# Will this change to a Trainium2 kernel pass its check?

The kernel runs 3 model parts in a row (lintf, moonenc, read2) on the 8 cores of one Trainium2 chip. It is written with Tile and Bass and kept as a source tree under src/, which a build step joins into one file. The check builds it, runs it in the instruction-level simulator with the race detector on, and compares the outputs with a reference. The source before the change passes.

## The change

~~~diff
--- a/src/common/stream.py
+++ b/src/common/stream.py
@@ -4,16 +4,17 @@
     def __init__(self, k):
         self.k = k
         self.ring = [k.tc.alloc_semaphore(f"load{r}") for r in range(RING)]
-    def run(self, name, first, loads, pace=0):
+    def run(self, name, first, loads, pace=0, queues=1):
         k, done = self.k, {}
         with k.tc.tile_critical(name=name, done=done):
             if pace:
                 k.nc.sync.wait_ge(k.pace, pace)
             for n, (tensor, dst, src) in enumerate(loads):
                 slot, turn = (first + n) % RING, n // RING
+                queue = (k.nc.sync, k.nc.scalar)[n % queues]
                 if turn:
-                    k.nc.sync.wait_ge(self.ring[slot], 16 * turn)
-                k.nc.sync.dma_start(out=dst, in_=src).then_inc(self.ring[slot], 16)
+                    queue.wait_ge(self.ring[slot], 16 * turn)
+                queue.dma_start(out=dst, in_=src).then_inc(self.ring[slot], 16)
                 done[(self.ring[slot], 16 * turn + 16)] = [tensor]
             whole(done)
         return first + len(loads)
--- a/src/lintf/fold.py
+++ b/src/lintf/fold.py
@@ -4,14 +4,14 @@
 def weights(k, t, n):
     engine, event = (k.nc.scalar, k.e2) if n < 4 else (k.nc.vector, k.e3)
     gain = constants.column(k, "lintf_g_a")
-    flips.gain_out(engine, t.w_g[:, n], t.w_qkv[:, n], gain[:, n:n + 1]).then_inc(event, 1)
+    flips.gain_out(engine, t.w_g[:, :, n, :], t.w_qkv[:, :, n, :], gain[:, n:n + 1]).then_inc(event, 1)
 def sums(k, t):
     nc = k.nc
     for j in range(2):
         for n in range(KT):
-            nc.tensor.matmul(k.banks[7][:, j:j + 1], t.w_qkv[:, n, j, :], k.const.early[:, 8 + n:9 + n], start=n == 0, stop=n == KT - 1)
+            nc.tensor.matmul(k.banks[7][:, j:j + 1], t.w_qkv[:, j, n, :], k.const.early[:, 8 + n:9 + n], start=n == 0, stop=n == KT - 1)
     for n in range(KT):
-        put = nc.tensor.matmul(k.banks[6][:1, :128], k.const.early[:, 8 + n:9 + n], t.w_qkv[:, n, 2, :], start=n == 0, stop=n == KT - 1)
+        put = nc.tensor.matmul(k.banks[6][:1, :128], k.const.early[:, 8 + n:9 + n], t.w_qkv[:, 2, n, :], start=n == 0, stop=n == KT - 1)
     put.then_inc(k.e1, 1)
 def biases(k, t):
     nc, c = k.nc, k.const
--- a/src/lintf/layer.py
+++ b/src/lintf/layer.py
@@ -8,10 +8,11 @@
         gain = exchange.scatter(cc, 0, t.mixA[:], t.mixT[:].rearrange("p s i a -> p s (i a)"), "R p S t -> S p R t")
         exchange.arrived(cc, 0, gain, t.mixA)
 def project_and_share(k, t):
-    with exchange.open_(k, 1, t.h2A) as cc:
+    with exchange.open_(k, 2, *t.h2A) as cc:
         outproj.run(k, t)
-        gain = exchange.gather(cc, 0, t.h2A[:], t.h2T[:], "R p k t -> S p R k t")
-        exchange.arrived(cc, 0, gain, t.h2A)
+        gains = [exchange.gather(cc, c, t.h2A[c][:], t.h2T[c][:], "R p k t -> S p R k t") for c in range(2)]
+        for c in range(2):
+            exchange.arrived(cc, c, gains[c], t.h2A[c])
 def expand_and_share(k, t):
     with exchange.open_(k, 1, t.part) as cc:
         mlp.run(k, t)
--- a/src/lintf/mlp.py
+++ b/src/lintf/mlp.py
@@ -1,53 +1,57 @@
 from src.common import constants
 from src.common.core import Act, whole
 from src.lintf.config import KT, TILES
-def up(k, t, n):
+HALF = KT // 2
+def up(k, t, n, piece):
     c, m = n // 4, n % 4
-    if n >= 4:
-        k.nc.tensor.wait_ge(k.mm_a, n - 3)
-    out = k.banks[n % 4][:, :384].rearrange("p (r t) -> p r t", r=4)
-    for kk in range(KT):
-        put = k.nc.tensor.matmul(out, t.w_up[:, kk, m * 128:m * 128 + 128], t.h2A[:, 4 * c:4 * c + 4, kk, :], start=kk == 0, stop=kk == KT - 1)
-    put.then_inc(k.mm, 1)
-    if n == 0:
-        k.nc.tensor.nop().then_inc(k.pace, 1)
+    out = k.banks[n][:, :384].rearrange("p (r t) -> p r t", r=4)
+    for kk in range(HALF):
+        put = k.nc.tensor.matmul(out, t.w_up[:, HALF * piece + kk, m * 128:m * 128 + 128], t.h2A[piece][:, 4 * c:4 * c + 4, kk, :],
+                                 start=piece + kk == 0, stop=HALF * piece + kk == KT - 1)
+    if piece:
+        put.then_inc(k.mm, 1)
 def gelu(k, t, n):
     c, m = n // 4, n % 4
     k.nc.scalar.wait_ge(k.mm, n + 1)
-    src = k.banks[n % 4][:, :384].rearrange("p (r i a) -> p r i a", r=4, i=TILES)
+    src = k.banks[n][:, :384].rearrange("p (r i a) -> p r i a", r=4, i=TILES)
     dst = t.hidT[:, m, :, 64 * c:64 * c + 64].rearrange("p i (r a) -> p r i a", r=4)
     bias = constants.column(k, "lintf_b_mup")
     k.nc.scalar.activation(dst, src, Act.Gelu_apprx_tanh, bias=bias[:, m:m + 1]).then_inc(k.mm_a, 1)
 def down(k, t, n):
     i, c = n // 2, n % 2
-    if n >= 4:
+    if n < 4:
+        k.nc.tensor.wait_ge(k.mm_a, 8)
+    else:
         k.nc.tensor.wait_ge((k.pv_a, k.pv_d)[c], i - 1)
     for kk in range(4):
-        put = k.nc.tensor.matmul(k.banks[4 + n % 4][:], t.hidT[:, kk, i, :], t.w_dn[:, kk, 512 * c:512 * c + 512], start=kk == 0, stop=kk == 3)
+        put = k.nc.tensor.matmul(k.banks[n % 4][:], t.hidT[:, kk, i, :], t.w_dn[:, kk, 512 * c:512 * c + 512], start=kk == 0, stop=kk == 3)
     put.then_inc(k.pv, 1)
 def keep(k, t, n):
     i, c = n // 2, n % 2
     engine, event = ((k.nc.scalar, k.pv_a), (k.nc.vector, k.pv_d))[c]
     engine.wait_ge(k.pv, n + 1)
     copy = engine.tensor_copy if c else engine.copy
-    copy(t.yp[i][:, 512 * c:512 * c + 512], k.banks[4 + n % 4][:]).then_inc(event, 1)
+    copy(t.yp[i][:, 512 * c:512 * c + 512], k.banks[n % 4][:]).then_inc(event, 1)
 def run(k, t):
     done, b = {}, k.banks
     with k.tc.tile_critical(name="lintf_mlp", done=done):
-        for n in range(8):
-            up(k, t, n)
-            gelu(k, t, n)
-        k.nc.tensor.wait_ge(k.mm_a, 8)
+        for piece in range(2):
+            for n in range(8):
+                up(k, t, n, piece)
+                if piece:
+                    gelu(k, t, n)
+            if not piece:
+                k.nc.tensor.nop().then_inc(k.pace, 1)
         for n in range(2 * TILES):
             down(k, t, n)
             keep(k, t, n)
-        done[(k.mm, 8)] = [t.h2A, t.w_up, *b[:4]]
-        done[(k.mm_a, 8)] = [t.hidT, k.const.cols, *b[:4]]
-        done[(k.pv, 12)] = [t.hidT, t.w_dn, *b[4:]]
+        done[(k.mm, 8)] = [*t.h2A, t.w_up, *b]
+        done[(k.mm_a, 8)] = [t.hidT, k.const.cols, *b]
+        done[(k.pv, 12)] = [t.hidT, t.w_dn, *b[:4]]
         for i in range(TILES):
             done[(k.pv_a, i + 1)] = [t.yp[i]]
             done[(k.pv_d, i + 1)] = [t.yp[i]]
-        done[(k.pv_a, 6)] += [b[4], b[6]]
-        done[(k.pv_d, 6)] += [b[5], b[7]]
+        done[(k.pv_a, 6)] += [b[0], b[2]]
+        done[(k.pv_d, 6)] += [b[1], b[3]]
         whole(done)
 
--- a/src/lintf/outproj.py
+++ b/src/lintf/outproj.py
@@ -38,7 +38,7 @@
     nc.vector.wait_ge(k.flip, 2)
     for g, engine in enumerate((nc.scalar, nc.vector)):
         for n in range(4 * g, 4 * g + 4):
-            put = flips.gain_out(engine, t.h2T[:, n, :], k.half(FLIP_BANKS[g])[:, (n - 4 * g) * OWN:(n - 4 * g + 1) * OWN],
+            put = flips.gain_out(engine, t.h2T[g][:, n - 4 * g, :], k.half(FLIP_BANKS[g])[:, (n - 4 * g) * OWN:(n - 4 * g + 1) * OWN],
                                  gain[:, n:n + 1], bias[:, n:n + 1])
         put.then_inc((k.flip_a, k.flip_d)[g], 1)
 def run(k, t):
@@ -54,7 +54,7 @@
         done[(k.mm_d, 2)] = [t.xr, t.res, b[0], b[1]]
         done[(k.e0, 1)] = [t.res, t.h2, k.norm.root, k.norm.shift]
         done[(k.flip, 2)] = [t.h2, c.ident, b[2], b[3]]
-        done[(k.flip_a, 1)] = [t.h2T, c.late_f, b[2]]
-        done[(k.flip_d, 1)] = [t.h2T, c.late_f, b[3]]
+        done[(k.flip_a, 1)] = [t.h2T[0], c.late_f, b[2]]
+        done[(k.flip_d, 1)] = [t.h2T[1], c.late_f, b[3]]
         whole(done)
 
--- a/src/lintf/plan.py
+++ b/src/lintf/plan.py
@@ -4,16 +4,16 @@
     t = k.arena.place_all("lintf", [
         *((f"x{i}", "table", 2048 * i, (128, 1024), BF) for i in range(6)),
         ("hT", "table", 12288, (128, 8, 768), BF),
-        ("w_qkv", "table", 24576, (128, 8, 3, 128), BF),
+        ("w_qkv", "table", 24576, (128, 3, 8, 128), BF),
         ("h", "table", 30720, (128, 3, 1024), BF),
         ("elu", "table", 36864, (128, 4, 384), F32),
-        ("w_g", "table", 43008, (128, 8, 3, 128), BF),
+        ("w_g", "table", 43008, (128, 3, 8, 128), BF),
         ("row", "table", 49152, (1, 1, 128), F32),
         ("rows", "table", 49664, (1, 2, 128), BF),
         ("w_o", "flip", 0, (128, 8, 1024), BF),
         ("w_up", "flip", 16384, (128, 8, 512), BF),
         ("w_dn", "flip", 24576, (128, 4, 1024), BF),
-        ("h2A", "flip", 32768, (128, 8, 8, 96), BF),
+        *((f"h2A{c}", "flip", 32768 + 6144 * c, (128, 8, 4, 96), BF) for c in range(2)),
         ("hidT", "flip", 45056, (128, 4, 6, 128), BF),
         ("qT", "flip", 51200, (128, 768), BF),
         ("kT", "flip", 52736, (128, 768), BF),
@@ -25,26 +25,28 @@
         ("mixT", "live", 15392, (128, 8, 6, 16), BF),
         ("mixA", "live", 16928, (128, 8, 96), BF),
         ("res", "live", 18464, (96, 1024), F32),
-        ("h2T", "live", 22560, (128, 8, 96), BF),
+        *((f"h2T{c}", "live", 22560 + 768 * c, (128, 4, 96), BF) for c in range(2)),
         ("xr", "live", 24096, (96, 1024), BF),
         ("h2", "live", 26144, (96, 1024), BF),
         ("y0", "flip", 16384, (96, 1024), BF),
     ])
     t.x = [getattr(t, f"x{i}") for i in range(6)]
+    t.h2A, t.h2T = [t.h2A0, t.h2A1], [t.h2T0, t.h2T1]
     t.yp = [getattr(t, f"yp{i}") for i in range(6)]
     return t
 def first_loads(t, ins):
     x = ins["lintf_x"]
     loads = [(t.x[i], t.x[i][:], x[128 * i:128 * i + 128, :]) for i in range(6)]
     for j, n in enumerate(("w_q", "w_k", "w_v")):
-        loads.append((t.w_qkv, t.w_qkv[:, :, j, :], ins["lintf_" + n].rearrange("(p k) n -> p k n", p=128)))
+        loads.append((t.w_qkv, t.w_qkv[:, j], ins["lintf_" + n].rearrange("(p k) n -> p k n", p=128)))
     return loads
-def later_loads(k, t, ins, pid):
+def later_loads(t, ins):
     loads = []
     for w, n, order, parts in ((t.w_o, "w_o", "(k p)", 4), (t.w_up, "w_mup", "(p k)", 2), (t.w_dn, "w_mdown", "(k p)", 2)):
         src = ins["lintf_" + n].rearrange(f"{order} n -> p k n", p=128)
         step = src.shape[1] // parts
         loads += [(w, w[:, c * step:(c + 1) * step, :], src[:, c * step:(c + 1) * step, :]) for c in range(parts)]
-    own = [(t.xr, t.xr[16 * i:16 * i + 16, :], ins["lintf_x"][bass.ds(pid * 16 + 128 * i, 16), :]) for i in range(6)]
-    return own + loads
+    return loads
+def own_loads(t, ins, pid):
+    return [(t.xr, t.xr[16 * i:16 * i + 16, :], ins["lintf_x"][bass.ds(pid * 16 + 128 * i, 16), :]) for i in range(6)]
 
--- a/src/lintf/qkv.py
+++ b/src/lintf/qkv.py
@@ -8,7 +8,7 @@
 def project(k, t, c, which):
     ps = k.banks[BANKS[c][which]]
     for n in range(KT):
-        put = k.nc.tensor.matmul(ps[:, :384], t.w_g[:, n, which, :], t.hT[:, n, c * 384:c * 384 + 384], start=n == 0, stop=n == KT - 1)
+        put = k.nc.tensor.matmul(ps[:, :384], t.w_g[:, which, n, :], t.hT[:, n, c * 384:c * 384 + 384], start=n == 0, stop=n == KT - 1)
     put.then_inc(k.mm, 1)
 def values(k, t, c):
     nc, ps = k.nc, k.banks[BANKS[c][2]]
@@ -16,7 +16,7 @@
     for i in range(3):
         out, at = ps[:, i * 128:i * 128 + 128], (3 * c + i) * 128
         for n in range(KT):
-            nc.tensor.matmul(out, t.hT[:, n, at:at + 128], t.w_g[:, n, 2, :], start=n == 0, stop=False)
+            nc.tensor.matmul(out, t.hT[:, n, at:at + 128], t.w_g[:, 2, n, :], start=n == 0, stop=False)
         for j in range(2):
             put = nc.tensor.matmul(out, k.const.ones[:1, :], t.rows[:, j, :], start=False, stop=j == 1)
     put.then_inc(k.val, 1)
--- a/src/moonenc/attend.py
+++ b/src/moonenc/attend.py
@@ -2,8 +2,8 @@
 from src.common.core import whole
 from src.moonenc import mlp, outproj, scores, weigh
 from src.moonenc.plan import weight
-def run(k, t, l):
-    done = {}
+def attention(k, t, l):
+    done, b = {}, k.banks
     with k.tc.tile_critical(name=f"moon_attend{l}", done=done):
         tensor(k, t)
         for p in range(4):
@@ -16,38 +16,43 @@
             for u in range(4):
                 weigh.exp(k, t, 4 * p + u)
         weigh.divide(k, t)
+        done[(k.score, 16)] = [t.qT, t.kA, b[0], b[1], b[2]]
+        done[(k.score_d, 16)] = [t.mx, b[0], b[1], b[2]]
+        done[(k.low, 4)] = [t.mx, t.hd_q]
+        done[(k.flip, 4)] = [t.hd_q, k.const.ident, b[7]]
+        done[(k.flip_a, 4)] = [t.qM, b[7]]
+        done[(k.e0, 4)] = [t.kA, t.kB]
+        done[(k.mm, 16)] = [t.kB, t.qM, b[3], b[4], b[5]]
+        done[(k.exp, 16)] = [t.pT, b[3], b[4], b[5]]
+        done[(k.pv, 4)] = [t.pT, t.vA, b[6]]
+        done[(k.pv_d, 1)] = [t.mix, t.inv, b[6]]
+        whole(done)
+def tensor(k, t):
+    for n in range(7):
+        scores.multiply(k, t, n)
+    for p in range(4):
+        scores.flip(k, t, p)
+        if p < 3:
+            scores.multiply(k, t, 4 * p + 7)
+        if p >= 1:
+            weigh.values(k, t, p - 1)
+        for u in range(4):
+            weigh.multiply(k, t, 4 * p + u)
+            if p < 2 and u < 3:
+                scores.multiply(k, t, 4 * p + 8 + u)
+    weigh.values(k, t, 3)
+def tail(k, t, l):
+    done, c, b = {}, k.const, k.banks
+    with k.tc.tile_critical(name=f"moon_tail{l}", done=done):
         outproj.run(k, t, l)
         mlp.run(k, t, l)
-        finish(k, t, l, done)
+        norms.finish(k, done, 1, t.x)
+        done[(k.flip, 4)] = [t.h, t.mix, c.ident, b[5], b[7]]
+        done[(k.flip_a, 2)] = [t.mT, t.hT, c.late_f, b[7]]
+        done[(k.flip_d, 2)] = [t.mT, t.hT, c.late_f, b[5]]
+        done[(k.mm, 1)] = [t.mT, weight(t, "w_o", l)]
+        done[(k.mm, 5)] = [t.hT, t.gT, weight(t, "w_up", l), weight(t, "w_dn", l), weight(t, "b_dn", l), c.ones, *b[:5]]
+        done[(k.mm_a, 3)] = [t.gT, b[1], b[2], b[3]]
+        done[(k.mm_d, 2)] = [t.x, b[0], b[4]]
         whole(done)
-def tensor(k, t):
-    for p in range(5):
-        if p < 4:
-            for u in range(4):
-                scores.multiply(k, t, 4 * p + u)
-        if p >= 1:
-            scores.flip(k, t, p - 1)
-        if p >= 2:
-            weigh.values(k, t, p - 2)
-        if p >= 1:
-            for u in range(4):
-                weigh.multiply(k, t, 4 * (p - 1) + u)
-    weigh.values(k, t, 3)
-def finish(k, t, l, done):
-    c, b = k.const, k.banks
-    norms.finish(k, done, 1, t.x)
-    done[(k.score, 16)] = [t.qT, t.kA, b[0], b[1], b[2]]
-    done[(k.score_d, 16)] = [t.mx, b[0], b[1], b[2]]
-    done[(k.low, 4)] = [t.mx, t.hd_q]
-    done[(k.flip, 8)] = [t.hd_q, t.h, t.mix, c.ident, b[5], b[7]]
-    done[(k.flip_a, 6)] = [t.qM, t.mT, t.hT, c.late_f, b[7]]
-    done[(k.flip_d, 2)] = [t.mT, t.hT, c.late_f, b[5]]
-    done[(k.e0, 4)] = [t.kA, t.kB]
-    done[(k.mm, 17)] = [t.kB, t.qM, t.mT, weight(t, "w_o", l)]
-    done[(k.mm, 21)] = [t.hT, t.gT, weight(t, "w_up", l), weight(t, "w_dn", l), weight(t, "b_dn", l), c.ones, *b[:6]]
-    done[(k.exp, 16)] = [t.pT, b[3], b[4], b[5]]
-    done[(k.pv, 4)] = [t.pT, t.vA, b[6]]
-    done[(k.pv_d, 1)] = [t.mix, t.inv, b[6]]
-    done[(k.mm_a, 3)] = [t.gT, b[1], b[2], b[3]]
-    done[(k.mm_d, 2)] = [t.x, b[0], b[4]]
 
--- a/src/moonenc/layer.py
+++ b/src/moonenc/layer.py
@@ -12,7 +12,9 @@
         exchange.arrived(cc, 0, keys, t.kA)
         exchange.arrived(cc, 1, values, t.vA)
 def attend(k, t, l):
-    second.run(k, t, l)
+    second.attention(k, t, l)
+def tail(k, t, l):
+    second.tail(k, t, l)
 def round_rows(k, t):
     k.nc.vector.tensor_copy(t.y1[:], t.x[:])
 def give(k, t):
--- a/src/moonenc/mlp.py
+++ b/src/moonenc/mlp.py
@@ -12,13 +12,13 @@
     put.then_inc(k.mm, 1)
 def gelu(k, t, g):
     first, last = GROUPS[g]
-    k.nc.scalar.wait_ge(k.mm, 18 + g)
+    k.nc.scalar.wait_ge(k.mm, 2 + g)
     k.nc.scalar.activation(t.gT[:, first:last, :].rearrange("p m t -> p (m t)"), k.banks[1 + g][:, :OWN * (last - first)],
                            Act.Gelu_apprx_tanh).then_inc(k.mm_a, 1)
 def run(k, t, l):
     nc = k.nc
-    norm.run(k, t, "moonenc_g_m", l, 6, 5, 1)
-    norm.ready(k, 5, 1)
+    norm.run(k, t, "moonenc_g_m", l, 2, 1, 1)
+    norm.ready(k, 1, 1)
     nc.scalar.preload_act_table(Act.Gelu_apprx_tanh)
     for g in range(3):
         up(k, t, l, g)
@@ -31,6 +31,6 @@
         for m in range(first, last):
             put = nc.tensor.matmul(out, t.gT[:, m, :], w[:, m, :], start=False, stop=m == 12)
     put.then_inc(k.mm, 1)
-    nc.vector.wait_ge(k.mm, 21)
+    nc.vector.wait_ge(k.mm, 5)
     nc.vector.tensor_tensor(t.x[:], out, t.x[:], op=Alu.add).then_inc(k.mm_d, 1)
 
--- a/src/moonenc/outproj.py
+++ b/src/moonenc/outproj.py
@@ -5,22 +5,19 @@
 BANKS = (7, 5)
 def run(k, t, l):
     nc = k.nc
-    nc.tensor.wait_ge(k.pv_d, 1)
     for g in range(2):
-        nc.tensor.wait_ge((k.flip_a, k.exp)[g], (4, 16)[g])
         flips.flip(k, BANKS[g], [t.mix[:, n::KT] for n in (2 * g, 2 * g + 1)], OWN).then_inc(k.flip, 1)
         engine = (nc.scalar, nc.vector)[g]
-        engine.wait_ge(k.flip, 5 + g)
+        engine.wait_ge(k.flip, 1 + g)
         src = k.half(BANKS[g])[:KP, :2 * OWN].rearrange("p (k t) -> p k t", k=2)
         flips.copy_out(engine, t.mT[:, 2 * g:2 * g + 2, :], src).then_inc((k.flip_a, k.flip_d)[g], 1)
-    nc.tensor.wait_ge(k.flip_a, 5)
+    nc.tensor.wait_ge(k.flip_a, 1)
     nc.tensor.wait_ge(k.flip_d, 1)
-    nc.tensor.wait_ge(k.score_d, 16)
     w = weight(t, "w_o", l)
     for kk in range(KT):
         put = nc.tensor.matmul(k.banks[0][:OWN, :WIDTH], t.mT[:, kk, :], w[:, kk, :], start=kk == 0, stop=kk == KT - 1)
     put.then_inc(k.mm, 1)
-    nc.vector.wait_ge(k.mm, 17)
+    nc.vector.wait_ge(k.mm, 1)
     nc.vector.tensor_tensor(t.x[:], k.banks[0][:OWN, :WIDTH], t.x[:], op=Alu.add).then_inc(k.mm_d, 1)
     nc.vector.drain()
 
--- a/src/read2/merge.py
+++ b/src/read2/merge.py
@@ -1,24 +1,37 @@
 from src.common.core import Act, Alu, AX, whole
+from src.read2.config import WIDTH
+def weights(k, t):
+    nc = k.nc
+    nc.vector.tensor_reduce(t.tiny[:, 0:1], t.sA[:, :, 0], axis=AX.X, op=Alu.max, negate=True).then_inc(k.e0, 1)
+    nc.scalar.wait_ge(k.e0, 1)
+    nc.scalar.activation(t.wt[:], t.sA[:, :, 0], Act.Exp, bias=t.tiny[:, 0:1]).then_inc(k.e1, 1)
+    nc.vector.wait_ge(k.e1, 1)
+    nc.vector.tensor_tensor(t.wt[:], t.wt[:], t.sA[:, :, 1], op=Alu.mult)
+    nc.vector.drain()
+    nc.vector.tensor_reduce(t.tiny[:, 1:2], t.wt[:], axis=AX.X, op=Alu.add)
+    nc.vector.drain()
+    nc.vector.reciprocal(t.tiny[:, 2:3], t.tiny[:, 1:2])
+    nc.vector.drain()
+    for r in range(8):
+        nc.vector.tensor_scalar(t.diag[:, r, :], k.const.ident[:], t.wt[:, r:r + 1], t.tiny[:, 2:3], op0=Alu.mult, op1=Alu.mult).then_inc(k.e2, 1)
 def run(k, t):
-    nc, done = k.nc, {}
+    nc, done, b = k.nc, {}, k.banks
     with k.tc.tile_critical(name="read_merge", done=done):
-        nc.vector.tensor_reduce(t.tiny[:, 0:1], t.sA[:, :, 0], axis=AX.X, op=Alu.max, negate=True).then_inc(k.e0, 1)
-        nc.scalar.wait_ge(k.e0, 1)
-        nc.scalar.activation(t.wt[:], t.sA[:, :, 0], Act.Exp, bias=t.tiny[:, 0:1]).then_inc(k.e1, 1)
-        nc.vector.wait_ge(k.e1, 1)
-        nc.vector.tensor_tensor(t.wt[:], t.wt[:], t.sA[:, :, 1], op=Alu.mult)
-        nc.vector.drain()
-        nc.vector.tensor_reduce(t.tiny[:, 1:2], t.wt[:], axis=AX.X, op=Alu.add)
-        nc.vector.drain()
-        nc.vector.reciprocal(t.tiny[:, 2:3], t.tiny[:, 1:2])
-        nc.vector.tensor_scalar(t.fin[:], t.oA[:, 0, :], t.wt[:, 0:1], None, op0=Alu.mult)
-        for r in range(1, 8):
-            nc.vector.drain()
-            nc.vector.scalar_tensor_tensor(t.fin[:], t.oA[:, r, :], t.wt[:, r:r + 1], t.fin[:], op0=Alu.mult, op1=Alu.add)
-        nc.vector.drain()
-        nc.vector.tensor_scalar(t.res[:], t.fin[:], t.tiny[:, 2:3], None, op0=Alu.mult).then_inc(k.e2, 1)
+        weights(k, t)
+        for r in range(8):
+            nc.tensor.wait_ge(k.e2, r + 1)
+            for bank, first, last in ((0, 0, 512), (1, 512, WIDTH)):
+                put = nc.tensor.matmul(b[bank][:, :last - first], t.diag[:, r, :], t.oA[:, r, first:last], start=r == 0, stop=r == 7)
+        put.then_inc(k.mm, 1)
+        nc.scalar.wait_ge(k.mm, 1)
+        nc.scalar.copy(t.res[:, :512], b[0][:]).then_inc(k.mm_a, 1)
+        nc.vector.wait_ge(k.mm, 1)
+        nc.vector.tensor_copy(t.res[:, 512:], b[1][:, :WIDTH - 512]).then_inc(k.mm_d, 1)
         done[(k.e0, 1)] = [t.sA]
         done[(k.e1, 1)] = [t.sA, t.tiny]
-        done[(k.e2, 1)] = [t.sA, t.wt, t.tiny, t.oA, t.fin, t.res]
+        done[(k.e2, 8)] = [t.sA, t.wt, t.tiny, t.diag, k.const.ident]
+        done[(k.mm, 1)] = [t.diag, t.oA, b[0], b[1]]
+        done[(k.mm_a, 1)] = [t.res, b[0]]
+        done[(k.mm_d, 1)] = [t.res, b[1]]
         whole(done)
 
--- a/src/read2/plan.py
+++ b/src/read2/plan.py
@@ -9,7 +9,7 @@
         ("PT", "moon", 3072, (128, 3, 4, 128), BF),
         ("acc", "moon", 6144, (128, 576), F32),
         ("o", "moon", 8448, (128, 576), BF),
-        ("fin", "moon", 9600, (128, 576), F32),
+        ("diag", "moon", 9600, (128, 8, 128), BF),
         ("w_gu", "moon", 13312, (128, 5, 2, 192), BF),
         ("w_dn", "moon", 17152, (96, 2, 640), BF),
         ("x2", "moon", 19712, (16, 2, 640), BF),
--- a/src/schedule.py
+++ b/src/schedule.py
@@ -15,13 +15,16 @@
         program(k, lt, mt, rt, ins, outs)
     k.close()
 def program(k, lt, mt, rt, ins, outs):
-    weights, pid = stream.Stream(k), k.nc.sync.partition_id()
+    weights = stream.Stream(k)
     tables = read2_plan.table_loads(rt, ins)
-    n = weights.run("load_first", 0, constants.early_loads(k.const, ins) + lintf_plan.first_loads(lt, ins))
+    first = lintf_plan.first_loads(lt, ins) + constants.early_loads(k.const, ins)
+    n = weights.run("load_first", 0, first, queues=2)
+    pid = k.nc.sync.partition_id()
     norms.prepare(k)
     constants.prepare(k)
-    late = constants.late_loads(k.const, ins) + moonenc_plan.angle_loads(mt, ins, pid)
-    n = weights.run("load_lintf", n, lintf_plan.later_loads(k, lt, ins, pid) + late + moonenc_plan.qkvo_loads(mt, ins, 0))
+    n = weights.run("load_lintf", n, lintf_plan.later_loads(lt, ins) + moonenc_plan.qkvo_loads(mt, ins, 0))
+    small = lintf_plan.own_loads(lt, ins, pid) + constants.late_loads(k.const, ins) + moonenc_plan.angle_loads(mt, ins, pid)
+    n = weights.run("load_small", n, small)
     lintf.attend_and_share(k, lt)
     constants.turn_late(k)
     lintf.project_and_share(k, lt)
@@ -35,11 +38,13 @@
     moonenc.enter_and_share(k, mt, 0)
     table.run(k, rt, 3)
     moonenc.attend(k, mt, 0)
+    every = lintf.give(k, lt)
+    moonenc.tail(k, mt, 0)
     n = weights.run("load_moon1", n, moonenc_plan.mlp_loads(mt, ins, 1) + tables[:2] + moonenc_plan.qkvo_loads(mt, ins, 1), pace=4)
     moonenc.enter_and_share(k, mt, 1)
     table.run(k, rt, 4)
-    every = lintf.give(k, lt)
     moonenc.attend(k, mt, 1)
+    moonenc.tail(k, mt, 1)
     n = weights.run("load_read", n, read2_plan.mlp_loads(rt, ins), pace=5)
     lintf.store(k, every, outs[0])
     moonenc.round_rows(k, mt)
~~~

## Review

This look reads src/common/stream.py as it stands before the change. How is RING set, and what do first and turn do to the semaphore thresholds?

~~~text
$ cat -n src/common/stream.py | sed -n '1,19p'
1	from src.common.core import whole
2	RING = 16
3	class Stream:
4	    def __init__(self, k):
5	        self.k = k
6	        self.ring = [k.tc.alloc_semaphore(f"load{r}") for r in range(RING)]
7	    def run(self, name, first, loads, pace=0):
8	        k, done = self.k, {}
9	        with k.tc.tile_critical(name=name, done=done):
10	            if pace:
11	                k.nc.sync.wait_ge(k.pace, pace)
12	            for n, (tensor, dst, src) in enumerate(loads):
13	                slot, turn = (first + n) % RING, n // RING
14	                if turn:
15	                    k.nc.sync.wait_ge(self.ring[slot], 16 * turn)
16	                k.nc.sync.dma_start(out=dst, in_=src).then_inc(self.ring[slot], 16)
17	                done[(self.ring[slot], 16 * turn + 16)] = [tensor]
18	            whole(done)
19	        return first + len(loads)
~~~

stream.py lines 13 to 17 count turn from zero in each section, so thresholds of the ring likely restart in each section. Where do docs/ describe tile_critical and its done entries?

~~~text
$ grep -rnE tile_critical docs
(library or docs, not printed)
~~~

The grep pointed to docs/trainium-docs/programming-models/02-tile.md lines 118 to 140 for the body and the done argument. This look reads the page. What must done cover, and how are later users of a tensor ordered?

~~~text
$ cat -n docs/trainium-docs/programming-models/02-tile.md | sed -n '114,180p'
(library or docs, not printed)
~~~

This look reads src/moonenc/scores.py. Which waits does multiply use?

~~~text
$ cat -n src/moonenc/scores.py | sed -n '1,28p'
1	from src.common import flips
2	from src.common.core import Alu, AX
3	from src.moonenc.config import HEAD, OWN, PAD
4	def multiply(k, t, n):
5	    p, u, half = n // 4, n % 2, n // 2 % 2
6	    rows = slice(PAD * u, PAD * u + HEAD)
7	    if n >= 3:
8	        k.nc.tensor.wait_ge(k.score_d, n - 2)
9	    out = k.banks[n % 3][:OWN, :384].rearrange("p (r t) -> p r t", r=4)
10	    k.nc.tensor.matmul(out, t.qT[rows, p, :], t.kA[rows, 4 * half:4 * half + 4, p, :], start=True, stop=True).then_inc(k.score, 1)
11	    if n == 8:
12	        k.nc.tensor.nop().then_inc(k.pace, 1)
13	def maximum(k, t, n):
14	    p, u, half = n // 4, n % 2, n // 2 % 2
15	    k.nc.vector.wait_ge(k.score, n + 1)
16	    k.nc.vector.tensor_reduce(t.mx[:, 2 * p + u, half:half + 1], k.banks[n % 3][:OWN, :384], axis=AX.X, op=Alu.max).then_inc(k.score_d, 1)
17	def negate(k, t, p):
18	    k.nc.vector.drain()
19	    k.nc.vector.tensor_reduce(t.hd_q[:, 2 * p:2 * p + 2, HEAD], t.mx[:, 2 * p:2 * p + 2, :], axis=AX.X, op=Alu.max,
20	                              negate=True).then_inc(k.low, 1)
21	def flip(k, t, p):
22	    k.nc.tensor.wait_ge(k.low, p + 1)
23	    if p:
24	        k.nc.tensor.wait_ge(k.flip_a, p)
25	    flips.flip(k, 7, [t.hd_q[:, 2 * p:2 * p + 2, :].rearrange("p h e -> p (h e)")], OWN).then_inc(k.flip, 1)
26	def keep(k, t, p):
27	    k.nc.scalar.wait_ge(k.flip, p + 1)
28	    flips.copy_out(k.nc.scalar, t.qM[:, p, :], k.half(7)[:, :OWN]).then_inc(k.flip_a, 1)
~~~

This look reads src/moonenc/weigh.py, whose multiply and values are interleaved with multiply and flip of scores.py in the new tensor order. Which counts of flip_a, exp, pv and e0 gate banks 3 to 6?

~~~text
$ cat -n src/moonenc/weigh.py | sed -n '1,37p'
1	from src.common.core import Act, Alu
2	from src.moonenc.config import AUG, HEAD, HEADS, OWN, PAD, SCALE
3	def order(k, t, p):
4	    src = t.kA[:, :, p, :].rearrange("p r (i a) -> p i r a", i=6)
5	    k.nc.gpsimd.tensor_copy(t.kB[:, p].rearrange("p i (r a) -> p i r a", r=8), src).then_inc(k.e0, 1)
6	def multiply(k, t, n):
7	    p, u, half = n // 4, n % 2, n // 2 % 2
8	    rows = slice(PAD * u, PAD * u + AUG)
9	    k.nc.tensor.wait_ge(k.flip_a, p + 1)
10	    k.nc.tensor.wait_ge(k.e0, p + 1)
11	    if n >= 3:
12	        k.nc.tensor.wait_ge(k.exp, n - 2)
13	    for j in range(3):
14	        i = 3 * half + j
15	        put = k.nc.tensor.matmul(k.banks[3 + n % 3][:, OWN * j:OWN * j + OWN], t.kB[rows, p, i, :], t.qM[rows, p, :],
16	                                 start=True, stop=True)
17	    put.then_inc(k.mm, 1)
18	def exp(k, t, n):
19	    k.nc.scalar.wait_ge(k.mm, n + 1)
20	    if n >= 4:
21	        k.nc.scalar.wait_ge(k.pv, n // 4)
22	    k.nc.scalar.activation(t.pT[:, n % 4].rearrange("p i t -> p (i t)"), k.banks[3 + n % 3][:, :3 * OWN], Act.Exp, scale=SCALE).then_inc(k.exp, 1)
23	def values(k, t, p):
24	    k.nc.tensor.wait_ge(k.exp, 4 * p + 4)
25	    for u in range(2):
26	        h = 2 * p + u
27	        for i in range(6):
28	            put = k.nc.tensor.matmul(k.banks[6][:OWN, AUG * h:AUG * h + AUG], t.pT[:, u + 2 * (i // 3), i % 3, :], t.vA[:, i, h, :],
29	                                     start=i == 0, stop=i == 5)
30	    put.then_inc(k.pv, 1)
31	def divide(k, t):
32	    nc, ps = k.nc, k.banks[6][:OWN, :AUG * HEADS].rearrange("p (h e) -> p h e", h=HEADS)
33	    nc.vector.wait_ge(k.pv, 4)
34	    nc.vector.reciprocal(t.inv[:], ps[:, :, HEAD])
35	    nc.vector.drain()
36	    inv = t.inv[:].rearrange("p (h o) -> p h o", o=1).to_broadcast([OWN, HEADS, HEAD])
37	    nc.vector.tensor_tensor(t.mix[:].rearrange("p (h e) -> p h e", h=HEADS), ps[:, :, :HEAD], inv, op=Alu.mult).then_inc(k.pv_d, 1)
~~~

This look reads src/moonenc/attend.py as it stands, lines 1 to 52, since the change does not print lines 10 to 15. In which order are scalar and vector instructions issued per pair p?

~~~text
$ cat -n src/moonenc/attend.py | sed -n '1,52p'
1	from src.common import norms
2	from src.common.core import whole
3	from src.moonenc import mlp, outproj, scores, weigh
4	from src.moonenc.plan import weight
5	def run(k, t, l):
6	    done = {}
7	    with k.tc.tile_critical(name=f"moon_attend{l}", done=done):
8	        tensor(k, t)
9	        for p in range(4):
10	            weigh.order(k, t, p)
11	        for p in range(4):
12	            for u in range(4):
13	                scores.maximum(k, t, 4 * p + u)
14	            scores.negate(k, t, p)
15	            scores.keep(k, t, p)
16	            for u in range(4):
17	                weigh.exp(k, t, 4 * p + u)
18	        weigh.divide(k, t)
19	        outproj.run(k, t, l)
20	        mlp.run(k, t, l)
21	        finish(k, t, l, done)
22	        whole(done)
23	def tensor(k, t):
24	    for p in range(5):
25	        if p < 4:
26	            for u in range(4):
27	                scores.multiply(k, t, 4 * p + u)
28	        if p >= 1:
29	            scores.flip(k, t, p - 1)
30	        if p >= 2:
31	            weigh.values(k, t, p - 2)
32	        if p >= 1:
33	            for u in range(4):
34	                weigh.multiply(k, t, 4 * (p - 1) + u)
35	    weigh.values(k, t, 3)
36	def finish(k, t, l, done):
37	    c, b = k.const, k.banks
38	    norms.finish(k, done, 1, t.x)
39	    done[(k.score, 16)] = [t.qT, t.kA, b[0], b[1], b[2]]
40	    done[(k.score_d, 16)] = [t.mx, b[0], b[1], b[2]]
41	    done[(k.low, 4)] = [t.mx, t.hd_q]
42	    done[(k.flip, 8)] = [t.hd_q, t.h, t.mix, c.ident, b[5], b[7]]
43	    done[(k.flip_a, 6)] = [t.qM, t.mT, t.hT, c.late_f, b[7]]
44	    done[(k.flip_d, 2)] = [t.mT, t.hT, c.late_f, b[5]]
45	    done[(k.e0, 4)] = [t.kA, t.kB]
46	    done[(k.mm, 17)] = [t.kB, t.qM, t.mT, weight(t, "w_o", l)]
47	    done[(k.mm, 21)] = [t.hT, t.gT, weight(t, "w_up", l), weight(t, "w_dn", l), weight(t, "b_dn", l), c.ones, *b[:6]]
48	    done[(k.exp, 16)] = [t.pT, b[3], b[4], b[5]]
49	    done[(k.pv, 4)] = [t.pT, t.vA, b[6]]
50	    done[(k.pv_d, 1)] = [t.mix, t.inv, b[6]]
51	    done[(k.mm_a, 3)] = [t.gT, b[1], b[2], b[3]]
52	    done[(k.mm_d, 2)] = [t.x, b[0], b[4]]
~~~

scores.py line 8, weigh.py lines 9 to 24 and attend.py lines 11 to 17 let the new order run: score 7 waits for maximum 4, score 15 for maximum 12, values p for exp 4p+3 already fed. This look reads src/moonenc/norm.py. Which counts do arguments 2, 1, 1 set?

~~~text
$ cat -n src/moonenc/norm.py | sed -n '1,23p'
1	from src.common import constants, flips, norms
2	from src.moonenc.config import EPS, KP, KT, OWN
3	BANKS = (7, 5)
4	def run(k, t, gain, l, flipped, left_a, left_d):
5	    nc = k.nc
6	    gains = constants.column(k, gain, 4 * l)
7	    norms.stats(k, 0, t.x[:], OWN, EPS)
8	    norms.shift(k, 0, OWN)
9	    norms.scale(k, 0, t.h[:], t.x[:], OWN)
10	    nc.tensor.wait_ge(k.scaled, 1)
11	    for g in range(2):
12	        nc.tensor.wait_ge((k.flip_a, k.flip_d)[g], (left_a, left_d)[g])
13	        blocks = [t.h[:, n::KT] for n in (2 * g, 2 * g + 1)]
14	        flips.flip(k, BANKS[g], blocks, OWN).then_inc(k.flip, 1)
15	        engine = (nc.scalar, nc.vector)[g]
16	        engine.wait_ge(k.flip, flipped + g + 1)
17	        for j in range(2):
18	            n = 2 * g + j
19	            put = flips.gain_out(engine, t.hT[:KP, n, :], k.half(BANKS[g])[:KP, j * OWN:(j + 1) * OWN], gains[:KP, n:n + 1])
20	        put.then_inc((k.flip_a, k.flip_d)[g], 1)
21	def ready(k, left_a, left_d):
22	    k.nc.tensor.wait_ge(k.flip_a, left_a + 1)
23	    k.nc.tensor.wait_ge(k.flip_d, left_d + 1)
~~~

This look reads src/moonenc/mlp.py. Which waits gate the banks and gT?

~~~text
$ cat -n src/moonenc/mlp.py | sed -n '1,35p'
1	from src.common.core import Act, Alu
2	from src.moonenc import norm
3	from src.moonenc.config import GROUPS, KP, KT, OWN, WIDTH
4	from src.moonenc.plan import weight
5	def up(k, t, l, g):
6	    w, (first, last) = weight(t, "w_up", l), GROUPS[g]
7	    for m in range(first, last):
8	        for kk in range(KT):
9	            rows = KP + (kk == KT - 1)
10	            put = k.nc.tensor.matmul(k.banks[1 + g][:, OWN * (m - first):OWN * (m - first + 1)], w[:rows, kk, 128 * m:128 * m + 128],
11	                                     t.hT[:rows, kk, :], start=kk == 0, stop=kk == KT - 1)
12	    put.then_inc(k.mm, 1)
13	def gelu(k, t, g):
14	    first, last = GROUPS[g]
15	    k.nc.scalar.wait_ge(k.mm, 18 + g)
16	    k.nc.scalar.activation(t.gT[:, first:last, :].rearrange("p m t -> p (m t)"), k.banks[1 + g][:, :OWN * (last - first)],
17	                           Act.Gelu_apprx_tanh).then_inc(k.mm_a, 1)
18	def run(k, t, l):
19	    nc = k.nc
20	    norm.run(k, t, "moonenc_g_m", l, 6, 5, 1)
21	    norm.ready(k, 5, 1)
22	    nc.scalar.preload_act_table(Act.Gelu_apprx_tanh)
23	    for g in range(3):
24	        up(k, t, l, g)
25	        gelu(k, t, g)
26	    nc.scalar.preload_act_table(Act.Exp)
27	    out, w = k.banks[4][:OWN, :WIDTH], weight(t, "w_dn", l)
28	    nc.tensor.matmul(out, k.const.ones[:1, :OWN], weight(t, "b_dn", l)[:], start=True, stop=False)
29	    for g, (first, last) in enumerate(GROUPS):
30	        nc.tensor.wait_ge(k.mm_a, g + 1)
31	        for m in range(first, last):
32	            put = nc.tensor.matmul(out, t.gT[:, m, :], w[:, m, :], start=False, stop=m == 12)
33	    put.then_inc(k.mm, 1)
34	    nc.vector.wait_ge(k.mm, 21)
35	    nc.vector.tensor_tensor(t.x[:], out, t.x[:], op=Alu.add).then_inc(k.mm_d, 1)
~~~

moonenc/norm.py lines 12 to 23 and mlp.py lines 15 and 34 fit the new counts: flips reach 4, flip_a and flip_d 2, mm 5. This look reads src/common/constants.py. How many loads does early_loads return for the two queues?

~~~text
$ cat -n src/common/constants.py | sed -n '1,80p'
1	from concourse.masks import make_identity
2	from src.common.core import Alu, BF, F32
3	COLUMNS = {
4	    "lintf_b_mup": (4, 128),
5	    "read2_g_m": (5, 128), "read2_g_out": (5, 128),
6	}
7	ROWS = sum(n for n, _ in COLUMNS.values())
8	STRAIGHT = {
9	    "lintf_g_a": (8, 128), "lintf_b_a": (8, 128), "lintf_b_q": (1, 128), "lintf_b_k": (1, 128),
10	    "lintf_g_m": (8, 128), "lintf_b_m": (8, 128),
11	    "moonenc_g_a": (8, 104), "moonenc_g_m": (8, 104),
12	}
13	FIRST = 4
14	WIDE = sum(n for n, _ in STRAIGHT.values())
15	def place(k):
16	    return k.arena.place_all("const", [
17	        ("ident", "const", 0, (128, 128), BF),
18	        ("mask", "const", 256, (128, 128), BF),
19	        ("ones", "const", 512, (128, 128), BF),
20	        ("raw", "const", 768, (ROWS, 128), BF),
21	        ("cols", "const", 1024, (128, ROWS), F32),
22	        ("early", "const", 1088, (128, 18), BF),
23	        ("late", "const", 1152, (128, WIDE - 18), BF),
24	        ("early_f", "const", 1216, (128, 18), F32),
25	        ("late_f", "const", 1312, (128, WIDE - 18), F32),
26	        ("bias", "const", 1440, (128, 4), F32),
27	        ("b_v", "const", 1472, (1, 128), BF),
28	        ("b_o", "const", 1728, (1, 1024), BF),
29	        ("b_mdown", "const", 3776, (1, 1024), BF),
30	    ])
31	def column(k, name, first=0):
32	    at = 0
33	    for other, (n, _) in COLUMNS.items():
34	        if other == name:
35	            return k.const.cols[:, at + first:at + n]
36	        at += n
37	    at = 0
38	    for other, (n, _) in STRAIGHT.items():
39	        if other == name:
40	            early = at < 18
41	            return (k.const.early_f if early else k.const.late_f)[:, at - 18 * (not early) + first:at - 18 * (not early) + n]
42	        at += n
43	    raise KeyError(name)
44	def straight(ins, names, tile):
45	    loads, at = [], 0
46	    for name in names:
47	        n, p = STRAIGHT[name]
48	        src = ins[name]
49	        layers = [src[l] for l in range(src.shape[0])] if len(src.shape) == 2 else [src]
50	        each = n // len(layers)
51	        for one in layers:
52	            loads.append((tile, tile[:p, at:at + each], one.rearrange("(p k) -> p k", k=each)))
53	            at += each
54	    return loads
55	def bias_row(ins, t, row):
56	    return (getattr(t, row), getattr(t, row)[:], ins["lintf_" + row].rearrange("(o n) -> o n", o=1))
57	def early_loads(t, ins):
58	    return straight(ins, list(STRAIGHT)[:FIRST], t.early) + [bias_row(ins, t, "b_v")]
59	def late_loads(t, ins):
60	    loads, at = straight(ins, list(STRAIGHT)[FIRST:], t.late), 0
61	    for name, (n, width) in COLUMNS.items():
62	        src = ins[name]
63	        full = src.shape[0] // width
64	        loads.append((t.raw, t.raw[at:at + full, :width], src[:full * width].rearrange("(n p) -> n p", p=width)))
65	        if full < n:
66	            rest = src.shape[0] - full * width
67	            for copy in range(width // rest):
68	                loads.append((t.raw, t.raw[at + full:at + n, copy * rest:(copy + 1) * rest], src[full * width:].rearrange("(o p) -> o p", o=1)))
69	        at += n
70	    return loads + [bias_row(ins, t, row) for row in ("b_o", "b_mdown")]
71	def prepare(k):
72	    nc, t = k.nc, k.const
73	    nc.gpsimd.memset(t.ident[:], 0.0)
74	    make_identity(nc, t.ident[:], nomemset=True)
75	    nc.gpsimd.memset(t.late[:], 0.0)
76	    nc.gpsimd.memset(t.ones[:], 1.0)
77	    nc.scalar.copy(t.early_f[:], t.early[:])
78	    nc.gpsimd.memset(t.mask[:], 1.0)
79	    nc.gpsimd.affine_select(out=t.mask[:], in_=t.mask[:], compare_op=Alu.is_ge, fill=0.0, base=0,
80	                            pattern=[[1, 128]], channel_multiplier=-1)
~~~

constants.py lines 57 to 58 give 4+1 = 5 early loads, so 9+5 = 14 loads stay below RING 16. This look reads src/moonenc/plan.py. Do tiles of attention share bytes with each other, or with tiles of the tail, under the new order?

~~~text
$ cat -n src/moonenc/plan.py | sed -n '1,57p'
1	import concourse.bass as bass
2	from src.common.core import BF, F32
3	from src.moonenc.config import KP
4	def place(k):
5	    rows = [(f"w_{n}{l}", "moon", 3328 * j, (KP, 4, 416), BF) for j, n in enumerate("qkvo") for l in range(2)]
6	    for l in range(2):
7	        at = 13312 + 24960 * l
8	        rows += [
9	            (f"w_up{l}", "moon", at, (KP + 1, 4, 1664), BF),
10	            (f"w_dn{l}", "moon", at + 13312, (128, 13, 416), BF),
11	            (f"b_dn{l}", "moon", at + 24128, (1, 416), BF),
12	        ]
13	    return k.arena.place_all("moon", rows + [
14	        ("kA", "live", 0, (128, 8, 4, 96), BF),
15	        ("vA", "live", 6144, (128, 6, 8, 53), BF),
16	        ("hd_k", "live", 11232, (96, 8, 64), BF),
17	        ("hd_q", "live", 12256, (96, 8, 64), BF),
18	        ("turn", "live", 20128, (96, 4, 8, 16, 2), F32),
19	        ("kB", "live", 20128, (128, 4, 6, 128), BF),
20	        ("gT", "live", 20128, (128, 13, 96), BF),
21	        ("mx", "live", 13280, (96, 8, 2), F32),
22	        ("inv", "live", 13344, (96, 8), F32),
23	        ("kT", "live", 13376, (128, 4, 96), BF),
24	        ("qT", "live", 14144, (128, 4, 96), BF),
25	        ("qM", "live", 14912, (128, 4, 96), BF),
26	        ("v", "live", 15680, (96, 8, 53), BF),
27	        ("h", "live", 16544, (96, 416), BF),
28	        ("hT", "live", 17376, (128, 4, 96), BF),
29	        ("x", "live", 18464, (96, 416), F32),
30	        ("mix", "live", 26272, (96, 416), BF),
31	        ("mT", "live", 27104, (KP, 4, 96), BF),
32	        ("pT", "live", 27872, (128, 4, 3, 96), BF),
33	        ("tab", "live", 30528, (96, 2, 16, 2), F32),
34	        ("raw", "live", 30784, (96, 2, 16), BF),
35	        ("y1", "live", 16544, (96, 416), BF),
36	    ])
37	def weight(t, name, l):
38	    return getattr(t, f"{name}{l}")
39	def loads(t, ins, l):
40	    return qkvo_loads(t, ins, l) + mlp_loads(t, ins, l)
41	def qkvo_loads(t, ins, l):
42	    out = []
43	    for n in "kvqo":
44	        w = weight(t, f"w_{n}", l)
45	        out.append((w, w[:], ins[f"moonenc_w_{n}"][l].rearrange("(p k) n -> p k n", p=KP)))
46	    return out
47	def mlp_loads(t, ins, l):
48	    up, dn, bd = (weight(t, n, l) for n in ("w_up", "w_dn", "b_dn"))
49	    return [
50	        (up, up[:KP], ins["moonenc_w_up"][l].rearrange("(p k) n -> p k n", p=KP)),
51	        (up, up[KP:, 3, :], ins["moonenc_b_up"][l].rearrange("(o n) -> o n", o=1)),
52	        (dn, dn[:], ins["moonenc_w_down"][l].rearrange("(k p) n -> p k n", p=128)),
53	        (bd, bd[:], ins["moonenc_b_down"][l].rearrange("(o n) -> o n", o=1)),
54	    ]
55	def angle_loads(t, ins, pid):
56	    return [(t.raw, t.raw[16 * i:16 * i + 16, j, :], ins[n][bass.ds(pid * 16 + 128 * i, 16), :])
57	            for j, n in enumerate(("moonenc_cos", "moonenc_sin")) for i in range(6)]
~~~

plan.py lines 14 to 32 answered the alias question: attention tiles share no bytes with each other, and gT shares bytes with kB across the new section edge, where Tile orders aliases. Does the changed kernel pass the check?

## Verdict

1. The change splits the h2A exchange and moonenc sections, reorders scores, moves give, uses two load queues and merges on the tensor engine.
2. Loads: 9+5 = 14 stay below RING 16, so no ring wait occurs in load_first.
3. Memory: diag ends at 9600+2048 = 11648, before 13312; h2A ends at 45056, where hidT begins.
4. lintf mlp: one bank per n holds its sum through both halves; mm rises in the second half alone, to 8. down waits mm_a 8, then pv_a or pv_d i-1 for its bank. Each half of h2T ends at flip_a or flip_d 1.
5. Risk that weighs most: the new order in attend. Score 7 waits for maximum 4 and score 15 for maximum 12, whose scores are already issued; values p waits for exp 4p+3, fed by weigh 4p+3; flip p follows keep p-1. No cycle results.
6. Split: the removed waits for pv_d, exp, flip_a and score_d are replaced by the done entries for mix and banks 0, 5 and 7. gT over kB is an alias that Tile orders at the edge. Tail counts are flip 4, flip_a 2, flip_d 2, mm 5.
7. Merge: bfloat16 rounding of diag stays open but likely small.

Forecast: passes.

## The check

~~~text
tile_stack_lintf_moonenc_read2.py: 41 modules, 1627 lines
Relative error of output 0 in the simulator: 3.072e-03
Relative error of output 1 in the simulator: 3.531e-03
Relative error of output 2 in the simulator: 9.107e-03
1 passed
~~~

## What the pass rests on

The check passed with relative errors 3.072e-03, 3.531e-03 and 9.107e-03, which answers the question of the verdict. The tail's own wait for pv_d on tensor is removed; the done entry of mix stands in its place. Does the kernel still pass when mix is listed as finished at pv 4, before divide has written it?

The old outproj.run held a wait for pv_d 1 before its transposes of mix. Now done[(k.pv_d, 1)] in the attention section makes Tile add that wait to the tail. Listed at pv 4 instead, mix counts as finished when tensor ends its own last values matmul, while divide on vector, which starts at pv 4, has yet to write it. Banks 7 and 5 do not depend on divide, so the first transpose should read mix too early, over bytes of h2 of lintf.

~~~diff
--- a/src/moonenc/attend.py
+++ b/src/moonenc/attend.py
@@ -24,8 +24,8 @@
         done[(k.e0, 4)] = [t.kA, t.kB]
         done[(k.mm, 16)] = [t.kB, t.qM, b[3], b[4], b[5]]
         done[(k.exp, 16)] = [t.pT, b[3], b[4], b[5]]
-        done[(k.pv, 4)] = [t.pT, t.vA, b[6]]
-        done[(k.pv_d, 1)] = [t.mix, t.inv, b[6]]
+        done[(k.pv, 4)] = [t.pT, t.vA, b[6], t.mix]
+        done[(k.pv_d, 1)] = [t.inv, b[6]]
         whole(done)
 def tensor(k, t):
     for n in range(7):
~~~

The build likely accepts the entry. In layer 0 the run likely stops at a tail transpose of mix with a bad read, bytes last written through h2 of lintf; failing that, with RaceCondition on mix.

~~~text
tile_stack_lintf_moonenc_read2.py: 41 modules, 1627 lines
Relative error of output 0 in the simulator: 3.072e-03
Relative error of output 1 in the simulator: 3.531e-03
Relative error of output 2 in the simulator: 9.107e-03
1 passed
~~~

The answer was that the kernel still passes with mix listed at pv 4, so these lines did not show what orders the tail's reads of mix. Order inside the body is the kernel's own. This look reads the changed src/moonenc/attend.py. Where does values stand against weigh.multiply in tensor?

~~~text
$ cat -n src/moonenc/attend.py | sed -n '1,58p'
1	from src.common import norms
2	from src.common.core import whole
3	from src.moonenc import mlp, outproj, scores, weigh
4	from src.moonenc.plan import weight
5	def attention(k, t, l):
6	    done, b = {}, k.banks
7	    with k.tc.tile_critical(name=f"moon_attend{l}", done=done):
8	        tensor(k, t)
9	        for p in range(4):
10	            weigh.order(k, t, p)
11	        for p in range(4):
12	            for u in range(4):
13	                scores.maximum(k, t, 4 * p + u)
14	            scores.negate(k, t, p)
15	            scores.keep(k, t, p)
16	            for u in range(4):
17	                weigh.exp(k, t, 4 * p + u)
18	        weigh.divide(k, t)
19	        done[(k.score, 16)] = [t.qT, t.kA, b[0], b[1], b[2]]
20	        done[(k.score_d, 16)] = [t.mx, b[0], b[1], b[2]]
21	        done[(k.low, 4)] = [t.mx, t.hd_q]
22	        done[(k.flip, 4)] = [t.hd_q, k.const.ident, b[7]]
23	        done[(k.flip_a, 4)] = [t.qM, b[7]]
24	        done[(k.e0, 4)] = [t.kA, t.kB]
25	        done[(k.mm, 16)] = [t.kB, t.qM, b[3], b[4], b[5]]
26	        done[(k.exp, 16)] = [t.pT, b[3], b[4], b[5]]
27	        done[(k.pv, 4)] = [t.pT, t.vA, b[6]]
28	        done[(k.pv_d, 1)] = [t.mix, t.inv, b[6]]
29	        whole(done)
30	def tensor(k, t):
31	    for n in range(7):
32	        scores.multiply(k, t, n)
33	    for p in range(4):
34	        scores.flip(k, t, p)
35	        if p < 3:
36	            scores.multiply(k, t, 4 * p + 7)
37	        if p >= 1:
38	            weigh.values(k, t, p - 1)
39	        for u in range(4):
40	            weigh.multiply(k, t, 4 * p + u)
41	            if p < 2 and u < 3:
42	                scores.multiply(k, t, 4 * p + 8 + u)
43	    weigh.values(k, t, 3)
44	def tail(k, t, l):
45	    done, c, b = {}, k.const, k.banks
46	    with k.tc.tile_critical(name=f"moon_tail{l}", done=done):
47	        outproj.run(k, t, l)
48	        mlp.run(k, t, l)
49	        norms.finish(k, done, 1, t.x)
50	        done[(k.flip, 4)] = [t.h, t.mix, c.ident, b[5], b[7]]
51	        done[(k.flip_a, 2)] = [t.mT, t.hT, c.late_f, b[7]]
52	        done[(k.flip_d, 2)] = [t.mT, t.hT, c.late_f, b[5]]
53	        done[(k.mm, 1)] = [t.mT, weight(t, "w_o", l)]
54	        done[(k.mm, 5)] = [t.hT, t.gT, weight(t, "w_up", l), weight(t, "w_dn", l), weight(t, "b_dn", l), c.ones, *b[:5]]
55	        done[(k.mm_a, 3)] = [t.gT, b[1], b[2], b[3]]
56	        done[(k.mm_d, 2)] = [t.x, b[0], b[4]]
57	        whole(done)
~~~

attend.py lines 37 to 40 answered the question: values p-1 stands ahead of the four weigh.multiply of pair p. weigh.py line 21 makes exp 4 wait for pv 1, and line 12 makes weigh 7 wait for exp 5. Does the kernel stop when values p-1 follows the four products?

The order on tensor in src/moonenc/attend.py guards against a cycle between tensor and scalar. exp 4 waits for pv 1 before it overwrites pT slot 0, and pv 1 comes from values 0. weigh.multiply 7 waits for exp 5, which counts exp 0 to 4. With values 0 behind weigh.multiply 7, tensor waits for exp to reach 5 while scalar waits for pv to reach 1, so neither proceeds and each core should stop in the first attention section.

~~~diff
--- a/src/moonenc/attend.py
+++ b/src/moonenc/attend.py
@@ -34,12 +34,12 @@
         scores.flip(k, t, p)
         if p < 3:
             scores.multiply(k, t, 4 * p + 7)
-        if p >= 1:
-            weigh.values(k, t, p - 1)
         for u in range(4):
             weigh.multiply(k, t, 4 * p + u)
             if p < 2 and u < 3:
                 scores.multiply(k, t, 4 * p + 8 + u)
+        if p >= 1:
+            weigh.values(k, t, p - 1)
     weigh.values(k, t, 3)
 def tail(k, t, l):
     done, c, b = {}, k.const, k.banks
~~~

A deadlock, likely of the run and not of the build: the message likely names waits for exp on tensor and for pv on scalar, in moonenc layer 0, with no outputs compared.

~~~text
tile_stack_lintf_moonenc_read2.py: 41 modules, 1627 lines
E   concourse.bass_interp.DeadlockException: Deadlock detected!
Core 0 deadlocked waiting for Sem119 (pv), sem=14 is_ge 15 in I-1708
Core 0 deadlocked waiting for Sem112 (exp), sem=10 is_ge 11 in I-1559
Core 0 deadlocked waiting for Sem116 (score), sem=33 is_ge 34 in I-1749
Core 0 deadlocked waiting for Sem108 (mm), sem=26 is_ge 36 in I-1931
Core 0 deadlocked waiting for Sem101 (stat), sem=8 is_ge 9 in I-4875
(cores stuck: [0, 1, 2, 3, 4, 5, 6, 7]; every core's waits and its program are in check.log)
1 failed
~~~

## Why

In src/moonenc/attend.py the order on tensor keeps weigh.values of pair p-1 ahead of the four weigh.multiply of pair p. In weigh.py, exp of index 4 on scalar waits for count 1 of pv, which values 0 supplies, and multiply 7 on tensor waits for count 5 of exp, which includes that exp. With values moved behind these products the run deadlocked, with waits one short on pv (14 of 15) and exp (10 of 11). The runs do not isolate the other parts of the change.

The first try slipped in holding that mix listed at pv 4 would be read too early: the kernel passed with the same three errors, and the runs do not show what orders that read.

In these runs the kernel passed with values p-1 ahead of the products of pair p, and deadlocked with them behind.

Read before the verdict: src/common/stream.py:1-19, docs/trainium-docs/programming-models/02-tile.md:114-180, src/moonenc/scores.py:1-28, src/moonenc/weigh.py:1-37, src/moonenc/attend.py:1-52, src/moonenc/norm.py:1-23, src/moonenc/mlp.py:1-35, src/common/constants.py:1-80, src/moonenc/plan.py:1-57.
